# Will this change to a Trainium2 kernel pass its check?

The kernel runs 3 model parts in a row (nomic, lumina, bloom560) on the 8 cores of one Trainium2 chip. It is written with Tile and Bass and kept as a source tree under src/, which a build step joins into one file. The check builds it, runs it in the instruction-level simulator with the race detector on, and compares the outputs with a reference. The source before the change passes.

## The change

~~~diff
--- a/src/bloom/cache.py
+++ b/src/bloom/cache.py
@@ -30,9 +30,12 @@
     rows = "(k p) c -> p k c"
     for i, name in enumerate("qkv"):
         load("b_wqkv", t["b_wqkv"][:, :, 128 * i:128 * (i + 1)], ins[f"bloom560_w_{name}"].rearrange(rows, p=128), after)
-    load("b_wo", t["b_wo"][:, :, :], ins["bloom560_w_o"].rearrange(rows, p=128), after)
     load("b_wu", t["b_wu"][:, :, :], ins["bloom560_w_up"].rearrange(rows, p=128), after)
     load("b_wd", t["b_wd"][:, :, :], ins["bloom560_w_down"].rearrange(rows, p=128), after)
+def out_projection(core, after):
+    view = core.ins["bloom560_w_o"].rearrange("(k p) c -> p k c", p=128)
+    for k in (0, 4):
+        core.stream.load("b_wo", core.t["b_wo"][:, k:k + 4, :], view[:, k:k + 4, :], after)
 def vectors(core):
     ins, p = core.ins, core.params
     for name in ("g_a", "b_a", "g_m", "b_m", "b_q", "b_k", "b_v", "b_o", "b_up"):
--- a/src/bloom/config.py
+++ b/src/bloom/config.py
@@ -8,7 +8,7 @@
     "bloom560_w_q": (None, ABH), "bloom560_w_k": (None, ABH), "bloom560_w_v": (None, ABH),
     "bloom560_b_q": (ABH,), "bloom560_b_k": (ABH,), "bloom560_b_v": (ABH,),
     "bloom560_k_past": (None, ABH, None, None), "bloom560_v_past": (None, ABH, None, None),
-    "bloom560_w_o": (None, ABH), "bloom560_b_o": (ABH,), "bloom560_slope": (ABH,),
+    "bloom560_slope": (ABH,),
     "bloom560_w_up": (None, ABH), "bloom560_b_up": (ABH,), "bloom560_w_down": (ABH, None),
 }
 
--- a/src/bloom/flow.py
+++ b/src/bloom/flow.py
@@ -1,4 +1,5 @@
 from src.bloom import attention as b_att
+from src.bloom import cache as b_cache
 from src.bloom import out as b_out
 from src.bloom import qkv as b_qkv
 def pause(n):
@@ -10,15 +11,15 @@
     yield from b_qkv.project(core)
     b_att.bias(core)
     yield from b_att.scores(core)
+    b_cache.out_projection(core, [core.pe.mark()])
     yield from pause(4)
     yield from b_att.mix(core)
     came = b_att.share(core, exchange)
-    yield from pause(10)
-    came = b_out.project(core, exchange, came)
-    yield from pause(13)
-    yield from b_out.ffn(core, came)
+    yield from pause(14)
+    yield from b_out.project(core, came)
+    yield from b_out.ffn(core)
     yield
     came = b_out.parts(core, exchange)
-    yield from pause(12)
+    yield from pause(14)
     core.y2 = b_out.total(core, came)
 
--- a/src/bloom/out.py
+++ b/src/bloom/out.py
@@ -2,22 +2,27 @@
 from src.common.mm import accumulate
 from src.bloom.config import B, D, FT, KD
 from src.bloom.norm import norm
-def project(core, exchange, came):
+def project(core, came):
     t, v, pe = core.t, core.nc.vector, core.nc.tensor
     bank = core.side.next()
-    ps = bank.take(pe)[:, 0:B]
+    ps = bank.take(pe)[:, 0:KD * B].rearrange("p (m b) -> p m b", b=B)
     core.stream.need(pe, "b_wo")
     came.wait(pe)
-    done = core.pe.by(accumulate(core, ps, [(t["b_wo"][:, k, :], t["b_mixes"][:, k, :]) for k in range(KD)]))
+    for m in range(KD):
+        inst = accumulate(core, ps[:, m, :], [(t["b_wo"][:, k, 128 * m:128 * (m + 1)], t["b_mixes"][:, k, :]) for k in range(KD)])
+        if m % 2 and m < KD - 1:
+            yield
+    done = core.pe.by(inst)
+    yield
     done.wait(v)
-    mark = core.dve.by(v.tensor_scalar_add(t["b_y"][:, :], ps, core.params.col("b_b_o")))
+    bias = core.params.col("b_b_o", 0, KD).unsqueeze(2).to_broadcast([128, KD, B])
+    mark = core.dve.by(v.tensor_add(t["b_y"][:, :, :], ps, bias))
     bank.give(mark)
-    return exchange.post("b_y", lambda r: [(to, t["b_ys"][:, r, :], t["b_y"][:, :]) for to in range(8)], [mark])
-def ffn(core, came):
+    mark.wait(v)
+    core.dve.by(v.tensor_add(t["b_x"][:, :, :], t["b_x"][:, :, :], t["b_y"][:, :, :])).wait(v)
+def ffn(core):
     t, v, pe = core.t, core.nc.vector, core.nc.tensor
-    came.wait(v)
     x = t["b_x"]
-    core.dve.by(v.tensor_add(x[:, :, :], x[:, :, :], t["b_ys"][:, :, :])).wait(v)
     yield from norm(core, x, "b_g_m", "b_b_m")
     bank = core.side.next()
     ps = bank.take(pe)[:, 0:FT * B].rearrange("p (m b) -> p m b", b=B)
--- a/src/bloom/plan.py
+++ b/src/bloom/plan.py
@@ -15,14 +15,13 @@
     a.take("b_P", [128, PAST + 4], BF16)
     Region(core, F1, WO, (L_FFN, END)).take("b_wd", [128, FT, D], BF16)
     c = Region(core, F2 + 6144 + 3072 + 6528, P, (L_FFN, END))
-    c.take("b_wo", [128, KD, 128], BF16)
+    Region(core, KEYS, F1, (B_FFN, END)).take("b_wo", [128, KD, D], BF16)
     c.take("b_parts", [128, D], BF16)
     s = core.t["spare"]
     s.life = (L_FFN, END)
     r = core.t["small"]
     r.life = (N_PREP, END)
     r.take("b_mixes", [128, KD, B], BF16)
-    r.take("b_ys", [128, KD, B], F32)
     s.take("b_xT", [128, KD, B], BF16)
     s.take("b_x", [128, KD, B], F32)
     s.take("b_c", [128, KD, B], F32)
@@ -39,7 +38,7 @@
     s.take("b_PT", [128, 4, 128], BF16)
     s.take("b_mix", [128, B], BF16)
     s.take("b_mid", [128, 2, B], F32)
-    s.take("b_y", [128, B], F32)
+    s.take("b_y", [128, KD, B], F32)
     s.take("b_pre", [128, FT, B], F32)
     s.take("b_hid", [128, FT, B], BF16)
     s.take("b_bias", [1, D], BF16)
--- a/src/lumina/ffn.py
+++ b/src/lumina/ffn.py
@@ -9,8 +9,8 @@
         self.core, self.view, self.slot = core, {}, {}
         self.kept = Ring(Slot(t[f"l_kept{i}"]) for i in range(2))
         self.ring = Ring(Slot(t[f"l_unit{i}"]) for i in range(10))
-        head = [("g", 0), ("u", 0), ("g", 1), ("u", 1), ("d", 0), ("d", 1)]
-        self.order = head + [(n, j) for j in range(2, FT // 2) for n in "gu"] + [("d", j) for j in range(2, FT // 2)]
+        head = [("g", 2), ("u", 2), ("g", 0), ("u", 0), ("g", 1), ("d", 0), ("d", 1), ("u", 1)]
+        self.order = head + [(n, j) for j in range(3, FT // 2) for n in "gu"] + [("d", j) for j in range(2, FT // 2)]
     def load(self, count, after=()):
         first = ((self.core.pid >> 1) & 3) * 2
         for name, j in self.order[:count]:
--- a/src/lumina/flow.py
+++ b/src/lumina/flow.py
@@ -41,21 +41,23 @@
     x2 = l_out.project(core, arrived)
     marks = l_out.normalize(core, x2)
     came, next_came = l_out.share(core, exchange, marks)
-    ready = l_out.join(core, came, next_came)
+    blocks, next_ready = l_out.join(core, came, next_came)
     b_att.prepare(core)
     core.stream.hold(came)
     core.l_units.load(3, core.now())
     b_att.loads(core)
     b_cache.weights(core, [*core.now(), y_came.left])
     l_ffn.start(core)
-    core.warm(core.banks.slot[7], 8)
-    for m in (ready, *marks):
+    core.warm(core.banks.slot[7], 6)
+    for m in (blocks, *marks):
         m.wait(pe)
+    l_ffn.hidden(core, core.l_units, (4, 5))
+    next_ready.wait(pe)
     l_ffn.hidden(core, core.l_units, range(EARLY))
     parts_came = l_ffn.early(core, exchange, core.dve.mark())
     steps = bloom.layer(core, exchange, parts_came, next_came)
     between = lambda: next(steps, None)
-    hid = l_ffn.hidden(core, core.l_units, range(EARLY, FT), between)
+    hid = l_ffn.hidden(core, core.l_units, range(6, FT), between)
     for q in range(len(PIECES)):
         bank, came = l_ffn.down(core, exchange, core.l_units, q, hid, between)
         l_fin.piece(core, exchange, q, bank, came)
--- a/src/lumina/out_proj.py
+++ b/src/lumina/out_proj.py
@@ -78,9 +78,9 @@
     return came, next_came
 def join(core, came, next_came):
     t, v = core.t, core.nc.vector
-    mark = core.dve.by(v.tensor_copy(t["l_H"][:, :, 0:BLOCK], t["l_h2T_own"][:, :, :]))
+    core.dve.by(v.tensor_copy(t["l_H"][:, :, 0:BLOCK], t["l_h2T_own"][:, :, :]))
     came.wait(v)
-    core.dve.by(v.tensor_copy(t["l_H"][:, :, BLOCK:2 * BLOCK], t["l_h2T"][:, :, :]))
+    blocks = core.dve.by(v.tensor_copy(t["l_H"][:, :, BLOCK:2 * BLOCK], t["l_h2T"][:, :, :]))
     next_came[0].wait(v)
-    return core.dve.by(v.tensor_copy(t["l_H"][:, :, 2 * BLOCK:], t["l_h2b"][:, :, :]))
+    return blocks, core.dve.by(v.tensor_copy(t["l_H"][:, :, 2 * BLOCK:], t["l_h2b"][:, :, :]))
 
--- a/src/nomic/flow.py
+++ b/src/nomic/flow.py
@@ -36,28 +36,31 @@
     core.warm(core.banks.slot[4], 8)
     core.ident_ready.wait(pe)
     turn = core.banks.ring(6, 7)
-    prep.turn_x(core, turn, range(5))
+    prep.turn_x(core, turn)
+    came = prep.share_x(core, exchange, [core.dve.mark(), core.act.mark()])
     ready = prep.tables(core)
-    prep.turn_x(core, turn, range(5, 10))
     bulk(core, core.pe.mark())
     prep.turn_tables(core, turn, ready)
     core.cast()
     core.mark_all(pe, v)
     rope = Rope(core, core.t["n_rope_at"], UNIT, "halves", core.banks.ring(0, 1), core.banks.ring(2, 3))
     core.stream.need(pe, "w_kA", "w_qA", "w_B")
-    jobs = [n_qkv.keys_a(core, c) for c in range(4)] + [n_qkv.queries_a(core, c) for c in range(2)] + [n_qkv.single_b(core, c) for c in range(4)]
-    vring = core.banks.ring(4, 5)
-    for i, job in enumerate(jobs):
-        rope.run(job)
-        if i > 1:
-            n_qkv.value(core, vring, i - 2)
+    kinds = {"k": n_qkv.keys_a, "q": n_qkv.queries_a, "s": n_qkv.single_b}
+    vring, tiles = core.banks.ring(4, 5), iter(range(10))
+    for i, (kind, chunk) in enumerate(("k0", "k1", "q0", "q1", "s0", "s1", "k2", "k3", "s2", "s3")):
+        if i == 6:
+            came.wait(pe)
+        rope.run(kinds[kind](core, int(chunk)))
+        if i not in (0, 6):
+            n_qkv.value(core, vring, next(tiles))
     rope.flush()
-    for kt in (8, 9):
+    for kt in tiles:
         n_qkv.value(core, vring, kt)
     core.dve.mark().wait(pe)
     padded.wait(pe)
     core.pin_table()
-    n_in.ffn(core, core.now())
+    came.left.wait(v)
+    n_in.ffn(core, [*core.now(), came.left])
     l_in.modulation(core)
     att = n_att.bound(core)
     att.begin((0, 1), [lambda: l_prep.spread(core)])
--- a/src/nomic/inputs.py
+++ b/src/nomic/inputs.py
@@ -2,16 +2,12 @@
 from src.common.heads import columns
 from src.nomic.config import D, MAIN, REST
 def early(core):
-    t, load, pid = core.t, core.stream.load, core.pid
-    sides = (pid & 1, (pid + 1) & 1)
-    for side, h in enumerate(sides):
-        mains = _side(core.ins["nomic_x"][256:, :], h, 4).rearrange("i p c -> p i c")
-        for i in (0, 2):
-            load(f"x{5 * side + i}", t["n_x_nat"][:, 5 * side + i:5 * side + i + 2, 0:D], mains[:, i:i + 2, :])
-        load(f"x{5 * side + 4}", t["n_x_nat"][:, 5 * side + 4, 0:D], _side(core.ins["nomic_x"][0:256, :], h, 1)[0])
-        if side == 0:
-            _projections(core, pid, ("w_kA", "w_qA"))
-    _projections(core, pid, ("w_B", "w_v"))
+    t, load, h = core.t, core.stream.load, core.pid & 1
+    mains = _side(core.ins["nomic_x"][256:, :], h, 4).rearrange("i p c -> p i c")
+    for i in (0, 2):
+        load(f"x{i}", t["n_x_nat"][:, i:i + 2, 0:D], mains[:, i:i + 2, :])
+    load("x4", t["n_x_nat"][:, 4, 0:D], _side(core.ins["nomic_x"][0:256, :], h, 1)[0])
+    _projections(core, core.pid, ("w_kA", "w_qA", "w_B", "w_v"))
 def _side(rows, h, tiles):
     return rows.rearrange("(two i p) c -> two i p c", two=2, i=tiles)[bass.ds(h, 1)].squeeze(0)
 def tables(core):
--- a/src/nomic/plan.py
+++ b/src/nomic/plan.py
@@ -30,7 +30,7 @@
     a.take("n_rs_main", [128, D], BF16, (N_FFN, N_FIN))
     a.take("n_rs_rest", [REST, D], BF16, (N_FFN, N_FIN))
     e = Region(core, F1, F2 + 1024, (N_PREP, N_QKV))
-    e.take("n_xT", [128, KD, T], BF16)
+    e.take("n_xT", [128, 2, KD, OWN], BF16)
     e.take("n_tabT", [128, 2, T], BF16)
     core.t["n_rope_at"] = Region(core, e.at, e.at + 4608, (N_QKV, N_QKV))
     e.take("n_x_nat", [128, 10, D + 256], BF16, (N_PREP, N_PREP))
--- a/src/nomic/prep.py
+++ b/src/nomic/prep.py
@@ -2,12 +2,10 @@
 from src.common.core import BF16
 from src.common.mm import transposes
 from src.nomic.config import BLOCK, D, KD, MAIN, REST
-def _places(tensor, tile):
-    side, i = divmod(tile, 5)
-    at = 4 * BLOCK * side
-    if i < 4:
-        return tensor[:, :, at + BLOCK * i:at + BLOCK * i + MAIN]
-    return tensor[:, :, at:at + 4 * BLOCK].rearrange("p k (i j) -> p k i j", j=BLOCK)[:, :, :, MAIN:]
+def _places(side, tile):
+    if tile < 4:
+        return side[:, :, BLOCK * tile:BLOCK * tile + MAIN]
+    return side.rearrange("p k (i j) -> p k i j", j=BLOCK)[:, :, :, MAIN:]
 def _moved(core, on_dve, out, in_, done):
     if on_dve:
         done.wait(core.nc.vector)
@@ -20,17 +18,19 @@
         out = x[:, :, D + 128 * n:D + 128 * (n + 1)].rearrange("p t (r c) -> p t r c", c=32)
         core.dve.by(v.tensor_copy(out, cs[:, n, :, :].unsqueeze(2).to_broadcast([128, 10, 4, 32])))
     return core.dve.mark()
-def turn_x(core, ring, tiles):
+def turn_x(core, ring):
     t, pe = core.t, core.nc.tensor
-    for tile in tiles:
-        core.stream.need(pe, f"x{tile - tile % 5 % 2 if tile % 5 < 4 else tile}")
+    for tile in range(5):
+        core.stream.need(pe, f"x{tile - tile % 2}")
         bank = ring.next()
         ps = half_words(bank.take(pe))[:, 0:D].rearrange("p (k c) -> p k c", c=128)
         done = core.pe.by(transposes(core, [(ps[:, k, :], t["n_x_nat"][:, tile, 128 * k:128 * (k + 1)]) for k in range(KD)]))
-        out = _places(t["n_xT"], tile)
-        src = ps if tile % 5 < 4 else ps.rearrange("p k (i j) -> p k i j", j=REST)
-        bank.give(_moved(core, tile % 2 == 0, out, src, done))
+        src = ps if tile < 4 else ps.rearrange("p k (i j) -> p k i j", j=REST)
+        bank.give(_moved(core, tile % 2 == 0, _places(t["n_xT"][:, 0, :, :], tile), src, done))
         core.warm(core.banks.slot[4], 2)
+def share_x(core, exchange, marks):
+    xT = core.t["n_xT"]
+    return exchange.post("n_xT", lambda r: [(r ^ 1, xT[:, 1, :, :], xT[:, 0, :, :])], marks)
 def turn_tables(core, ring, ready):
     t, pe = core.t, core.nc.tensor
     ready.wait(pe)
--- a/src/nomic/qkv.py
+++ b/src/nomic/qkv.py
@@ -5,7 +5,8 @@
 def _job(core, cols, chunk, stack, dests):
     t = core.t
     span = slice(UNIT * chunk, UNIT * (chunk + 1))
-    pairs = [(t["n_wqkv"][:, k, cols], t["n_xT"][:, k, span]) for k in range(KD)]
+    at = UNIT * (chunk % 2)
+    pairs = [(t["n_wqkv"][:, k, cols], t["n_xT"][:, chunk // 2, k, at:at + UNIT]) for k in range(KD)]
     tab = t["n_tabT"]
     stack = stack and t[stack][:, span]
     return Job(pairs, tab[:, 0, span], tab[:, 1, span], stack, [(r, 64, d[0:64, h, span]) for r, d, h in dests])
@@ -21,6 +22,7 @@
     core.stream.need(pe, "w_v")
     bank = ring.next()
     ps = bank.take(pe)[:, 0:64 * HEADS]
-    done = core.pe.by(accumulate(core, ps, [(t["n_xT"][:, k, 128 * kt:128 * (kt + 1)], t["n_wqkv"][:, k, 384:576]) for k in range(KD)]))
+    side, at = kt // 5, 128 * (kt % 5)
+    done = core.pe.by(accumulate(core, ps, [(t["n_xT"][:, side, k, at:at + 128], t["n_wqkv"][:, k, 384:576]) for k in range(KD)]))
     bank.give(core.on_act(t["n_V"][:, kt, :, 0:64], ps.rearrange("p (h e) -> p h e", e=64), "Copy", (done,)))
 
~~~

## Review

The change moves nomic x sharing to an exchange, enlarges b_wo, and reorders lumina loads. Which files does src/ hold, so that the memory, exchange and stream code can be opened?

~~~text
$ wc -l src/*
     1 src/NAME
    98 src/bloom/attention.py
    39 src/bloom/cache.py
    13 src/bloom/config.py
    23 src/bloom/flow.py
    31 src/bloom/norm.py
    58 src/bloom/out.py
    49 src/bloom/plan.py
    35 src/bloom/qkv.py
   206 src/build.py
    25 src/common/arena.py
   161 src/common/attention.py
    23 src/common/banks.py
    51 src/common/consts.py
    43 src/common/core.py
    83 src/common/exchange.py
    41 src/common/glu.py
     8 src/common/heads.py
     7 src/common/layout.py
    12 src/common/mm.py
    24 src/common/norms.py
    37 src/common/params.py
    88 src/common/rope.py
    36 src/common/sems.py
     1 src/common/stages.py
    21 src/common/stream.py
    20 src/common/topology.py
    30 src/lumina/attention.py
    16 src/lumina/config.py
    84 src/lumina/ffn.py
    25 src/lumina/finish.py
    63 src/lumina/flow.py
    60 src/lumina/fold.py
    29 src/lumina/handover.py
    30 src/lumina/inputs.py
    27 src/lumina/mod.py
    85 src/lumina/out_proj.py
    76 src/lumina/plan.py
    23 src/lumina/prep.py
    27 src/lumina/qkv.py
     8 src/main.py
    33 src/nomic/attention.py
    16 src/nomic/config.py
    59 src/nomic/ffn.py
    25 src/nomic/finish.py
   105 src/nomic/flow.py
    47 src/nomic/inputs.py
    66 src/nomic/out_proj.py
    57 src/nomic/plan.py
    52 src/nomic/prep.py
    25 src/nomic/qkv.py
    47 src/schedule.py
  2349 total
~~~

The last result listed the files of src/, among them src/common/exchange.py with 83 lines. How does exchange.post send, count and wait, and what does came.left stand for?

~~~text
$ cat -n src/common/exchange.py | sed -n '1,80p'
1	from concourse import bass
2	from src.common.sems import Mark
3	from src.common.topology import RANKS, address, die, engine_masks, rank_of
4	ROWS = 4
5	def _ones(masks):
6	    return sum(bin(m).count("1") for m in masks)
7	def _start(ap):
8	    return ap.start_partition() if str(ap.space).endswith("SB") or "SBUF" in str(ap.space) else 0
9	def _pieces(dst, src, engine, engines):
10	    at = (_start(dst) or _start(src)) // ROWS
11	    runs = sorted(range(engine, src.shape[0] // ROWS, engines), key=lambda j: ((at + j) >> 4, (at + j) & 7))
12	    first = len(runs) * engine // 16 % len(runs)
13	    return [([src[ROWS * j:ROWS * (j + 1)]], dst[ROWS * j:ROWS * (j + 1)]) for j in runs[first:] + runs[:first]]
14	class Post:
15	    def __init__(self, count, left, moves, after, near_only):
16	        self.count, self.left, self.after, self.near_only = count, left, after, near_only
17	        self.moves = [moves(r) for r in range(RANKS)]
18	        self._spread(16)
19	        if not self._even():
20	            self._spread(min(_ones([m]) for masks in self.masks for m in masks))
21	            assert self._even(), (self.came, self.own)
22	        count.n += max(self.came)
23	        left.n += max(self.own)
24	        self.mark = Mark(count, count.n)
25	        self.mark.left = Mark(left, left.n)
26	    def _spread(self, most):
27	        self.masks = [engine_masks(r, [(m[0], m[2].shape[0] // ROWS) for m in self.moves[r]], most, self.near_only) for r in range(RANKS)]
28	        self.own = [_ones(masks) for masks in self.masks]
29	        self.came = [0] * RANKS
30	        for moves, masks in zip(self.moves, self.masks):
31	            for (to, _, _), mask in zip(moves, masks):
32	                self.came[to] += _ones([mask])
33	    def _even(self):
34	        return len(set(self.came) - {0}) == 1 and len(set(self.own) - {0}) == 1
35	    def emit(self, pool, arm):
36	        r = rank_of(arm)
37	        for m in self.after:
38	            pool.wait_ge(m.count.sem, m.n)
39	        batch = []
40	        for (to, dst, src), mask in sorted(zip(self.moves[r], self.masks[r]), key=lambda m: die(m[0][0]) == die(r)):
41	            pa = address(arm, to)
42	            to_core = dict(rid=pa.rid, pnc=pa.pnc, write_sem=self.count.sem)
43	            if len(self.moves[r]) > 1:
44	                batch.append(bass.RemoteDMATransfer(dma_engine_mask=mask, srcs=[src], dsts=[bass.Dst(dst, **to_core)]))
45	                continue
46	            engines = [e for e in range(16) if mask >> e & 1]
47	            for i, e in enumerate(engines):
48	                pieces = [(s, [bass.Dst(d, **to_core)]) for s, d in _pieces(dst, src, i, len(engines))]
49	                batch.append(bass.RemoteDMATransfer(dma_engine_mask=1 << e, pieces=pieces))
50	        if batch:
51	            pool.remote_dma_fused(batch, local_sem=self.left.sem)
52	        else:
53	            pool.sem_inc(self.left.sem, max(self.own))
54	        if not self.came[r]:
55	            pool.sem_inc(self.count.sem, max(self.came))
56	class Chore:
57	    def __init__(self, count, build, after):
58	        self.count, self.build, self.after = count, build, after
59	        count.n += 1
60	        self.mark = Mark(count, count.n)
61	    def emit(self, pool, arm):
62	        for m in self.after:
63	            pool.wait_ge(m.count.sem, m.n)
64	        self.build(pool).then_inc(self.count.sem, 1)
65	class Exchange:
66	    def __init__(self, core):
67	        self.core, self.items = core, []
68	    def post(self, name, moves, after=(), near_only=False):
69	        p = Post(self.core.count(name), self.core.count(name + "_left"), moves, list(after), near_only)
70	        self.items.append(p)
71	        return p.mark
72	    def chore(self, build, after=()):
73	        c = Chore(self.core.pool, build, list(after))
74	        self.items.append(c)
75	        return c.mark
76	    def emit(self):
77	        pool = self.core.nc.gpsimd
78	        counts = {id(p.left): p.left for p in self.items if isinstance(p, Post)}
79	        for arm in pool.switch_core_id(n=256):
80	            for item in self.items:
~~~

The Post class showed that left counts the sends of a core and came the arrivals. The file list named src/bloom/plan.py with 49 lines. Where do b_wo, b_wd, b_parts and the key area lie before the change?

~~~text
$ cat -n src/bloom/plan.py | sed -n '1,49p'
1	from src.common.arena import Region
2	from src.common.core import BF16, F32
3	from src.common.layout import F1, F2, KEYS, P, P_WORK, S, WO
4	from src.common.stages import B_ATT, B_FFN, END, L_FFN, L_OUT, L_QKV, N_FIN, N_PREP
5	from src.bloom.config import B, D, FT, KD, PAST
6	def place(core):
7	    Region(core, KEYS, F1, (L_QKV, B_ATT)).take("b_KT", [128, B, PAST], BF16)
8	    Region(core, P, P + 16384, (L_OUT, B_ATT)).take("b_V", [128, B, 2, 256], BF16)
9	    Region(core, WO, F2, (N_FIN, N_FIN)).take("b_K", [128, B, 2, 256], BF16)
10	    Region(core, P_WORK, P_WORK + 6144, (L_FFN, END)).take("b_wqkv", [128, KD, 384], BF16)
11	    a = Region(core, P_WORK + 9216, S, (L_FFN, END))
12	    a.take("b_wu", [128, KD, 128 * FT], BF16)
13	    a.take("b_scores", [128, PAST + 4], F32)
14	    a.take("b_alibi", [128, PAST], F32)
15	    a.take("b_P", [128, PAST + 4], BF16)
16	    Region(core, F1, WO, (L_FFN, END)).take("b_wd", [128, FT, D], BF16)
17	    c = Region(core, F2 + 6144 + 3072 + 6528, P, (L_FFN, END))
18	    c.take("b_wo", [128, KD, 128], BF16)
19	    c.take("b_parts", [128, D], BF16)
20	    s = core.t["spare"]
21	    s.life = (L_FFN, END)
22	    r = core.t["small"]
23	    r.life = (N_PREP, END)
24	    r.take("b_mixes", [128, KD, B], BF16)
25	    r.take("b_ys", [128, KD, B], F32)
26	    s.take("b_xT", [128, KD, B], BF16)
27	    s.take("b_x", [128, KD, B], F32)
28	    s.take("b_c", [128, KD, B], F32)
29	    s.take("b_sq", [128, KD, B], F32)
30	    s.take("b_h", [128, KD, B], BF16)
31	    s.take("b_mom", [128, 3, B], F32)
32	    s.take("b_qkv", [128, 3, B], F32)
33	    s.take("b_Q", [128, B, 32], BF16)
34	    s.take("b_qk", [128, 4, 2, B], F32)
35	    s.take("b_one", [128, 1], F32)
36	    s.take("b_slope", [128, 2], BF16)
37	    s.take("b_stat", [128, 8], F32)
38	    s.take("b_diag", [128, 2, B], F32)
39	    s.take("b_PT", [128, 4, 128], BF16)
40	    s.take("b_mix", [128, B], BF16)
41	    s.take("b_mid", [128, 2, B], F32)
42	    s.take("b_y", [128, B], F32)
43	    s.take("b_pre", [128, FT, B], F32)
44	    s.take("b_hid", [128, FT, B], BF16)
45	    s.take("b_bias", [1, D], BF16)
46	    s.take("b_ones", [1, B], BF16)
47	    e = Region(core, F2 + 6144, F2 + 15744, (B_FFN, END))
48	    e.take("b_part", [B, D], BF16)
49	    e.take("b_out", [B, D], BF16)
~~~

The file list named src/lumina/plan.py with 76 lines. Which lumina tiles lie in the areas KEYS, F1, F2 and WO, and until which stage?

~~~text
$ cat -n src/lumina/plan.py | sed -n '1,76p'
1	from src.common.arena import Region
2	from src.common.core import BF16, F32
3	from src.common.layout import END, F1, F2, FFN_STATE, KEYS, P, P_FOLDED, P_MOD, P_TABLES, P_WORK, S, W, WO
4	from src.common.norms import Moments
5	from src.common.stages import L_ATT, L_FFN, L_FIN, L_OUT, L_QKV, N_ATT, N_FFN, N_FIN, N_OUT, N_PREP, N_QKV
6	from src.lumina.config import BLOCK, D, EARLY, FT, HEADS, KD, KX, MODS, NEXT, PAIR, T
7	def place(core, low):
8	    w = Region(core, W, W + 9 * 6144, (L_QKV, L_FFN))
9	    for i in range(9):
10	        w.take(f"l_kept{i}" if i < 2 else f"l_unit{i - 2}", [128, 3072], BF16)
11	    w = Region(core, FFN_STATE + 18432, F2, (L_FFN, L_FFN))
12	    for i in range(7, 10):
13	        w.take(f"l_unit{i}", [128, 3072], BF16)
14	    Region(core, WO, F2, (L_QKV, L_OUT)).take("l_wo", [128, KD, D], BF16)
15	    Region(core, P, P_FOLDED, (N_PREP, N_FFN)).take("l_wraw", [128, KD, 3 * 64 * HEADS], BF16)
16	    Region(core, P_FOLDED, P_MOD, (N_FFN, L_QKV)).take("l_wf", [128, KX, 3 * 64 * HEADS], BF16)
17	    Region(core, P_MOD, P_TABLES, (N_PREP, N_OUT)).take("l_wmod", [128, KD, MODS * 128], BF16)
18	    low.take("l_cs", [128, 2, T // 128, 32], BF16)
19	    e = Region(core, P_TABLES, S, (N_PREP, N_ATT))
20	    e.take("l_nat", [128, T // 128, 256], BF16)
21	    Region(core, P_TABLES, S, (N_FFN, L_OUT)).take("l_m2", [128, D], BF16)
22	    e.life = (N_QKV, L_QKV)
23	    e.take("l_tabT", [128, 2, T], BF16)
24	    low.take("l_m5", [128, D], BF16)
25	    Region(core, P_WORK, S, (N_FFN, N_FFN)).take("l_fold", [128, 2, 3 * 64 * HEADS], F32)
26	    Region(core, P_WORK, S, (N_FIN, N_FIN)).take("l_xn", [128, D // 2], BF16)
27	    Region(core, P_MOD, P_WORK, (N_FIN, L_QKV)).take("l_xnT", [128, 8, KX, BLOCK], BF16)
28	    core.t["l_rope_at"] = Region(core, P_WORK, P_TABLES, (L_QKV, L_QKV))
29	    core.t["l_att_at"] = Region(core, P_WORK, P_WORK + 10400, (L_ATT, L_ATT))
30	    o = Region(core, P_WORK, P_WORK + 10400, (L_OUT, L_OUT))
31	    o.take("l_xn2", [128, D], BF16)
32	    o.take("l_gated", [128, 2, D // 4], F32)
33	    Region(core, o.at, S, (L_FIN, L_FIN)).take("l_gated_y", [128, 512], F32)
34	    o.take("l_h2T_own", [128, KD, BLOCK], BF16, (L_OUT, L_FFN))
35	    e = Region(core, P + 16384, P_WORK, (L_OUT, L_FIN))
36	    e.take("l_h2b", [128, KD, NEXT], BF16)
37	    e.take("l_x2b", [128, 8, NEXT], F32)
38	    e.take("l_bparts", [128, 1024], BF16)
39	    e.take("l_x2b_own", [128, 8, NEXT], F32)
40	    e.take("l_h2b_own", [128, KD, NEXT], BF16)
41	    e.life = (L_FFN, L_FIN)
42	    e.take("l_hidb", [128, EARLY, NEXT], BF16)
43	    e.take("l_bpart", [NEXT, 1024], BF16)
44	    e.take("l_silu", [128, 2, PAIR + NEXT], BF16)
45	    core.t["spare"] = e
46	    s = Region(core, S, END, (N_PREP, L_FIN))
47	    s.take("l_scond", [128, KD], BF16)
48	    s.take("l_modc", [128, MODS], F32)
49	    s.take("l_modT", [128, 8, MODS], F32)
50	    s.take("l_plus", [128, 2, KD], F32)
51	    s.take("l_modb", [128, 8 * MODS], BF16)
52	    s.take("l_bias", [128, 2, 3], F32)
53	    s.take("l_vbias", [1, 64 * HEADS], BF16)
54	    s.take("l_ones", [1, 128], BF16)
55	    core.t["l_mo"] = [Moments(s, f"l_mo{i}", 4) for i in range(2)]
56	    core.t["small"] = s
57	    a = Region(core, F2, P, (L_QKV, L_ATT))
58	    a.take("l_KT", [128, HEADS, T], BF16)
59	    a.take("l_QT", [128, HEADS, T], BF16)
60	    a.take("l_V", [128, T // 128, HEADS, 128], BF16)
61	    a.life = (L_ATT, L_OUT)
62	    a.take("l_mixA", [128, T], BF16)
63	    a.take("l_mixB", [64, T], BF16)
64	    Region(core, F1 + 3072, WO, (L_QKV, L_OUT)).take("l_mixT", [128, KD, BLOCK], BF16)
65	    Region(core, F1 + 6144, WO, (L_QKV, L_ATT)).take("l_QA", [128, T], BF16)
66	    Region(core, W + 9 * 6144, KEYS, (L_QKV, L_ATT)).take("l_KA", [128, T], BF16)
67	    b = Region(core, F2, P, (L_OUT, L_FIN))
68	    b.take("l_x2", [128, D], F32)
69	    b.life = (L_OUT, L_FFN)
70	    b.take("l_h2T", [128, KD, BLOCK], BF16)
71	    b.take("l_H", [128, KD, PAIR + NEXT], BF16)
72	    g = Region(core, FFN_STATE, FFN_STATE + 18432, (L_FFN, L_FIN))
73	    g.take("l_rs", [128, D], BF16)
74	    g.take("l_y", [128, D], BF16)
75	    g.take("l_hidT", [128, FT, PAIR], BF16)
76	    g.take("l_part", [128, D], BF16)
~~~

The file list named src/lumina/ffn.py with 84 lines. How do the units, the ring of slots and the hidden function depend on the order list?

~~~text
$ cat -n src/lumina/ffn.py | sed -n '1,80p'
1	from concourse import bass
2	from src.common.glu import copy_out, tile, two_halves
3	from src.common.mm import accumulate
4	from src.common.sems import Ring, Slot
5	from src.lumina.config import BLOCK, EARLY, FT, KD, NEXT, PAIR
6	class Units:
7	    def __init__(self, core):
8	        t = core.t
9	        self.core, self.view, self.slot = core, {}, {}
10	        self.kept = Ring(Slot(t[f"l_kept{i}"]) for i in range(2))
11	        self.ring = Ring(Slot(t[f"l_unit{i}"]) for i in range(10))
12	        head = [("g", 0), ("u", 0), ("g", 1), ("u", 1), ("d", 0), ("d", 1)]
13	        self.order = head + [(n, j) for j in range(2, FT // 2) for n in "gu"] + [("d", j) for j in range(2, FT // 2)]
14	    def load(self, count, after=()):
15	        first = ((self.core.pid >> 1) & 3) * 2
16	        for name, j in self.order[:count]:
17	            slot = (self.kept if name == "d" and j < 2 else self.ring).next()
18	            at = ((first + j) & 7) * 256
19	            if name == "d":
20	                view = slot.view[:, :].rearrange("p (k c) -> p k c", k=2)
21	                src = self.core.ins["lumina_w_down"][bass.ds(at, 256), :].rearrange("(k p) c -> p k c", p=128)
22	            else:
23	                view = slot.view[:, :].rearrange("p (k c) -> p k c", k=KD)
24	                src = self.core.ins["lumina_w_gate" if name == "g" else "lumina_w_up"].rearrange("(k p) c -> p k c", p=128)[:, :, bass.ds(at, 256)]
25	            self.core.stream.load(f"l_{name}{j}", view, src, [*slot.owed, *after])
26	            self.view[name, j], self.slot[name, j] = view, slot
27	        del self.order[:count]
28	    def lhsT(self, name, m):
29	        if m % 2 == 0:
30	            self.core.stream.need(self.core.nc.tensor, f"l_{name}{m // 2}")
31	        return [self.view[name, m // 2][:, k, 128 * (m % 2):128 * (m % 2 + 1)] for k in range(KD)]
32	def start(core):
33	    t = core.t
34	    core.glu_banks = core.banks.ring(4, 5, 6, 7)
35	    core.l_silu = Ring(Slot(t["l_silu"][:, i, :]) for i in range(2))
36	    core.l_gated_y = Slot(t["l_gated_y"])
37	    core.l_down, core.side = core.banks.ring(0, 1), core.banks.ring(2, 3)
38	def hidden(core, units, tiles, between=lambda: None):
39	    t = core.t
40	    for m in tiles:
41	        early = m < EARLY
42	        width = PAIR + NEXT if early else PAIR
43	        dests = [(t["l_hidT"][:, m, :], lambda view: view[:, 0:PAIR])]
44	        if early:
45	            dests.append((t["l_hidb"][:, m, :], lambda view: view[:, PAIR:PAIR + NEXT]))
46	        mark = tile(core, units.lhsT("g", m), units.lhsT("u", m), [t["l_H"][:, k, 0:width] for k in range(KD)], width, core.l_silu, dests, between)
47	        if m % 2:
48	            for name in "gu":
49	                units.slot[name, m // 2].give(core.pe.mark())
50	            units.load(2)
51	    return mark
52	def early(core, exchange, ready):
53	    t, pe = core.t, core.nc.tensor
54	    ready.wait(pe)
55	    core.stream.need(pe, "l_d0", "l_d1")
56	    units = core.l_units.view
57	    mark = two_halves(core, core.side.next(), NEXT, [t["l_hidb"][:, m, :] for m in range(EARLY)],
58	                      lambda cols: [units["d", m // 2][:, m % 2, cols] for m in range(EARLY)], t["l_bpart"])
59	    return exchange.post("l_bparts", lambda r: [(to, t["l_bparts"][NEXT * r:NEXT * (r + 1), :], t["l_bpart"][:, :]) for to in range(8)], [mark])
60	PIECES = ((0, 512), (512, 512), (1024, 384), (1408, 128))
61	def _down(core, units, which, cols, ps, between):
62	    t = core.t
63	    for m in range(0, FT, 4):
64	        core.stream.need(core.nc.tensor, f"l_d{m // 2}", f"l_d{m // 2 + 1}")
65	        pairs = [(t["l_hidT"][:, i, which], units.view["d", i // 2][:, i % 2, cols]) for i in range(m, m + 4)]
66	        inst = accumulate(core, ps, pairs, start=m == 0, stop=m + 4 == FT and which == slice(BLOCK, PAIR))
67	        if m + 4 < FT:
68	            between()
69	    return core.pe.by(inst)
70	def down(core, exchange, units, q, ready, between):
71	    t, pe = core.t, core.nc.tensor
72	    first, n = PIECES[q]
73	    cols = slice(first, first + n)
74	    ready.wait(pe)
75	    bank = core.l_down.next()
76	    ps = bank.take(pe)[:, 0:n]
77	    mark = copy_out(core, True, t["l_part"][:, cols], ps, _down(core, units, slice(BLOCK, PAIR), cols, ps, between))
78	    bank.give(mark)
79	    came = exchange.post(f"l_rs{q}", lambda r: [(r ^ 1, t["l_rs"][:, cols], t["l_part"][:, cols])], [mark])
80	    between()
~~~

The earlier results showed names such as KEYS, F1, P and FFN_STATE without their values. What offsets does layout set?

~~~text
$ grep -rnE . src/common/layout.py
1:LOW, W, A, F1, WO, F2, P, S, END = 16512, 26624, 70400, 101248, 109568, 146432, 169728, 226304, 229368
2:P_FOLDED = P + 13824
3:P_MOD = P_FOLDED + 6912
4:P_WORK = P_MOD + 12288
5:P_TABLES = P_MOD + 27648
6:FFN_STATE = WO
7:KEYS = F1 - 16384
~~~

Units.load passes slot.owed and after to core.stream.load. Hazards to close: which slots the reordered l_units loads fill and after which marks, b_wo over b_KT, spare overflow, n_xT source overwrite, a kept slot's fill. Where is load called and with what count?

~~~text
$ grep -rnE 'l_units|Units\(|\.load\([0-9]|units\.|n_xT|_left|\.left' src
src/schedule.py:16:    for m in (core.pe.mark(), core.dve.mark(), core.pool.mark(), *(c.mark() for name, c in core.counts.items() if name.endswith("_left"))):
src/common/exchange.py:16:        self.count, self.left, self.after, self.near_only = count, left, after, near_only
src/common/exchange.py:25:        self.mark.left = Mark(left, left.n)
src/common/exchange.py:51:            pool.remote_dma_fused(batch, local_sem=self.left.sem)
src/common/exchange.py:53:            pool.sem_inc(self.left.sem, max(self.own))
src/common/exchange.py:69:        p = Post(self.core.count(name), self.core.count(name + "_left"), moves, list(after), near_only)
src/common/exchange.py:78:        counts = {id(p.left): p.left for p in self.items if isinstance(p, Post)}
src/nomic/flow.py:94:    lefts = [main_came.left, rest_came.left, *(m.left for m in arrived)]
src/nomic/flow.py:97:    core.l_units = l_ffn.Units(core)
src/nomic/flow.py:102:    core.l_units.load(7, [fed, *lefts])
src/nomic/flow.py:104:    core.l_units.load(2, [*core.kt_ready, *lefts])
src/nomic/plan.py:33:    e.take("n_xT", [128, KD, T], BF16)
src/nomic/qkv.py:8:    pairs = [(t["n_wqkv"][:, k, cols], t["n_xT"][:, k, span]) for k in range(KD)]
src/nomic/qkv.py:24:    done = core.pe.by(accumulate(core, ps, [(t["n_xT"][:, k, 128 * kt:128 * (kt + 1)], t["n_wqkv"][:, k, 384:576]) for k in range(KD)]))
src/nomic/prep.py:30:        out = _places(t["n_xT"], tile)
src/lumina/handover.py:28:    far = exchange.post("l_xnT_far", moves((4, 5, 6, 7)), [first.left])
src/lumina/flow.py:47:    core.l_units.load(3, core.now())
src/lumina/flow.py:49:    b_cache.weights(core, [*core.now(), y_came.left])
src/lumina/flow.py:54:    l_ffn.hidden(core, core.l_units, range(EARLY))
src/lumina/flow.py:58:    hid = l_ffn.hidden(core, core.l_units, range(EARLY, FT), between)
src/lumina/flow.py:60:        bank, came = l_ffn.down(core, exchange, core.l_units, q, hid, between)
src/lumina/ffn.py:46:        mark = tile(core, units.lhsT("g", m), units.lhsT("u", m), [t["l_H"][:, k, 0:width] for k in range(KD)], width, core.l_silu, dests, between)
src/lumina/ffn.py:49:                units.slot[name, m // 2].give(core.pe.mark())
src/lumina/ffn.py:50:            units.load(2)
src/lumina/ffn.py:56:    units = core.l_units.view
src/lumina/ffn.py:65:        pairs = [(t["l_hidT"][:, i, which], units.view["d", i // 2][:, i % 2, cols]) for i in range(m, m + 4)]
src/lumina/out_proj.py:18:        m.left.wait(v)
~~~

The loads 7, 2 and 3 fill the slots in the new order just as before. The diff loads b_wo after core.pe.mark() set behind scores. Which engines read b_KT in src/bloom/attention.py, and is the last such read counted in the mark?

~~~text
$ cat -n src/bloom/attention.py | sed -n '1,80p'
1	import numpy as np
2	from concourse import mybir
3	from src.common.banks import half_words
4	from src.common.mm import accumulate, transposes
5	from src.bloom.config import B, PAST, SCALE
6	TOP, SUM, INV, NEW, SLOPE = range(5)
7	def prepare(core):
8	    t, v = core.t, core.nc.vector
9	    core.dve.by(v.memset(t["b_Q"][:, :, :], 0.0))
10	    core.dve.by(v.memset(t["b_qk"][:, :, :, :], 0.0))
11	    core.dve.by(v.memset(t["b_one"][:, :], 1.0))
12	    core.dve.by(v.memset(t["b_ones"][:, :], 1.0))
13	def loads(core):
14	    t = core.t
15	    key = 4 * np.arange(128)[None, :] + np.arange(4)[:, None]
16	    table = core.nc.inline_tensor((PAST - key).reshape(1, PAST).astype(np.float32))
17	    after = core.now()
18	    core.stream.load("b_alibi", t["b_alibi"][:, :], table[:, :].to_broadcast([128, PAST]), after)
19	    core.stream.load("b_slope", t["b_slope"][:, :], core.ins["bloom560_slope"].unsqueeze(0).to_broadcast([128, 2]), after)
20	def bias(core):
21	    t, v, heads = core.t, core.nc.vector, core.c["spread_f32"]
22	    core.stream.need(v, "b_alibi", "b_slope")
23	    slope = t["b_stat"][:, SLOPE:SLOPE + 1]
24	    core.dve.by(v.tensor_mul(slope, t["b_slope"][:, 0:1], heads[:, 0:1])).wait(v)
25	    core.dve.by(v.scalar_tensor_tensor(slope, t["b_slope"][:, 1:2], heads[:, 64:65], slope, core.alu.mult, core.alu.add)).wait(v)
26	    core.dve.by(v.tensor_scalar_mul(slope, slope, -1.0)).wait(v)
27	    core.dve.by(v.tensor_scalar_mul(t["b_alibi"][:, :], t["b_alibi"][:, :], slope))
28	def scores(core):
29	    t, v, pe = core.t, core.nc.vector, core.nc.tensor
30	    core.dve.mark().wait(v)
31	    q, k = t["b_qkv"][:, 0, :], t["b_qkv"][:, 1, :]
32	    flat = t["b_Q"][:, :, :].rearrange("p b c -> p (b c)")
33	    for h in range(2):
34	        rows = slice(64 * h, 64 * (h + 1))
35	        core.dve.by(v.tensor_copy(flat[rows, B * h:B * h + 33 * (B - 1) + 1:33], q[rows, :]))
36	        four = lambda view: view[rows, :].unsqueeze(1).to_broadcast([64, 4, B])
37	        ready = core.dve.by(v.tensor_mul(t["b_qk"][rows, :, h, :], four(q), four(k)))
38	    bank, small = core.side.next(), core.side.next()
39	    ps = bank.take(pe)
40	    ready.wait(pe)
41	    for m in core.kt_ready:
42	        m.wait(pe)
43	    for i in range(4):
44	        for c in range(4):
45	            accumulate(core, ps[32 * c:32 * (c + 1), :], [(t["b_Q"][:, 4 * c + i, :], t["b_KT"][:, 4 * c + i, :])], start=i == 0, stop=i == 3)
46	    new = small.take(pe)[:, 0:1]
47	    done = core.pe.by(accumulate(core, new, [(t["b_qk"][:, :, :, :].rearrange("p c h b -> p (c h b)"), t["b_one"][:, :])]))
48	    yield
49	    stat, sc = t["b_stat"], t["b_scores"]
50	    done.wait(v)
51	    core.dve.by(v.scalar_tensor_tensor(sc[:, 0:PAST], ps, SCALE, t["b_alibi"][:, :], core.alu.mult, core.alu.add))
52	    mark = core.dve.by(v.tensor_scalar_mul(sc[:, PAST:PAST + 1], new, SCALE))
53	    bank.give(mark)
54	    small.give(mark)
55	    mark.wait(v)
56	    top = core.dve.by(v.tensor_reduce(stat[:, TOP:TOP + 1], sc[:, 0:PAST + 1], mybir.AxisListType.X, mybir.AluOpType.max, negate=True))
57	    done = core.on_act(t["b_P"][:, 0:PAST + 1], sc[:, 0:PAST + 1], "Exp", (top,), bias=stat[:, TOP:TOP + 1], accum_out=stat[:, SUM:SUM + 1])
58	    done.wait(v)
59	    core.dve.by(v.reciprocal(stat[:, INV:INV + 1], stat[:, SUM:SUM + 1])).wait(v)
60	    core.dve.by(v.tensor_mul(stat[:, NEW:NEW + 1], t["b_P"][:, PAST:PAST + 1], stat[:, INV:INV + 1])).wait(v)
61	    for i, col in enumerate((INV, NEW)):
62	        core.dve.by(v.tensor_scalar_mul(t["b_diag"][:, i, :], core.c["pick_f32"], stat[:, col:col + 1]))
63	    core.p_ready = done
64	def mix(core):
65	    t, v, pe = core.t, core.nc.vector, core.nc.tensor
66	    bank = core.side.next()
67	    ps = half_words(bank.take(pe))[:, 0:512].rearrange("p (j r) -> p j r", r=128)
68	    core.p_ready.wait(pe)
69	    done = core.pe.by(transposes(core, [(ps[:, j, :], t["b_P"][:, 128 * j:128 * (j + 1)]) for j in range(4)]))
70	    yield
71	    done.wait(v)
72	    turned = core.dve.by(v.tensor_copy(t["b_PT"][:, :, :], ps))
73	    bank.give(turned)
74	    bank = core.side.next()
75	    ps = bank.take(pe)
76	    core.stream.need(pe, "b_V")
77	    turned.wait(pe)
78	    spread = ps[:, 64:64 + 2 * B]
79	    accumulate(core, spread, [(core.c["spread_f32"], t["b_diag"][:, :, :].rearrange("p i b -> p (i b)"))])
80	    for part in range(4):
~~~

Scores marks its b_KT reads. The removal of the b_y exchange and the new pauses move the writes of b_part. How does src/bloom/out.py go from hidden to b_part and b_parts, and after which waits?

~~~text
$ cat -n src/bloom/out.py | sed -n '1,58p'
1	from src.common.glu import two_halves
2	from src.common.mm import accumulate
3	from src.bloom.config import B, D, FT, KD
4	from src.bloom.norm import norm
5	def project(core, exchange, came):
6	    t, v, pe = core.t, core.nc.vector, core.nc.tensor
7	    bank = core.side.next()
8	    ps = bank.take(pe)[:, 0:B]
9	    core.stream.need(pe, "b_wo")
10	    came.wait(pe)
11	    done = core.pe.by(accumulate(core, ps, [(t["b_wo"][:, k, :], t["b_mixes"][:, k, :]) for k in range(KD)]))
12	    done.wait(v)
13	    mark = core.dve.by(v.tensor_scalar_add(t["b_y"][:, :], ps, core.params.col("b_b_o")))
14	    bank.give(mark)
15	    return exchange.post("b_y", lambda r: [(to, t["b_ys"][:, r, :], t["b_y"][:, :]) for to in range(8)], [mark])
16	def ffn(core, came):
17	    t, v, pe = core.t, core.nc.vector, core.nc.tensor
18	    came.wait(v)
19	    x = t["b_x"]
20	    core.dve.by(v.tensor_add(x[:, :, :], x[:, :, :], t["b_ys"][:, :, :])).wait(v)
21	    yield from norm(core, x, "b_g_m", "b_b_m")
22	    bank = core.side.next()
23	    ps = bank.take(pe)[:, 0:FT * B].rearrange("p (m b) -> p m b", b=B)
24	    core.stream.need(pe, "b_wu")
25	    core.h_ready.wait(pe)
26	    for m in range(FT):
27	        accumulate(core, ps[:, m, :], [(t["b_wu"][:, k, 128 * m:128 * (m + 1)], t["b_h"][:, k, :]) for k in range(KD)])
28	    done = core.pe.by(core.last_matmul)
29	    yield
30	    done.wait(v)
31	    bias = core.params.col("b_b_up", 0, FT).unsqueeze(2).to_broadcast([128, FT, B])
32	    mark = core.dve.by(v.tensor_add(t["b_pre"][:, :, :], ps, bias))
33	    bank.give(mark)
34	    core.hid_ready = core.on_act(t["b_hid"][:, :, :], t["b_pre"][:, :, :], "Gelu_apprx_tanh", (mark,))
35	def parts(core, exchange):
36	    t, pe = core.t, core.nc.tensor
37	    core.stream.need(pe, "b_wd")
38	    core.hid_ready.wait(pe)
39	    mark = two_halves(core, core.side.next(), B, [t["b_hid"][:, m, :] for m in range(FT)],
40	                      lambda cols: [t["b_wd"][:, m, cols] for m in range(FT)], t["b_part"])
41	    return exchange.post("b_parts", lambda r: [(to, t["b_parts"][B * r:B * (r + 1), :], t["b_part"][:, :]) for to in range(8)], [mark])
42	def total(core, came):
43	    t, v, pe = core.t, core.nc.vector, core.nc.tensor
44	    core.stream.need(pe, "b_bias")
45	    came.wait(pe)
46	    marks = []
47	    for j in range(2):
48	        cols = slice(512 * j, 512 * (j + 1))
49	        bank = core.side.next()
50	        ps = bank.take(pe)[0:B, :]
51	        accumulate(core, ps, [(core.c["stack16"], t["b_parts"][:, cols])], stop=False)
52	        for i in range(4):
53	            k = 4 * j + i
54	            pe.matmul(ps[:, 128 * i:128 * (i + 1)], lhsT=t["b_x"][:, k, :], rhs=core.c["ident_f32"], start=False, stop=False, skip_group_check=True)
55	        core.pe.by(accumulate(core, ps, [(t["b_ones"][:, :], t["b_bias"][:, cols])], start=False)).wait(v)
56	        marks.append(core.dve.by(v.tensor_copy(t["b_out"][:, cols], ps)))
57	        bank.give(marks[-1])
58	    return marks
~~~

The plan of the spare area needs the value of NEXT and EARLY. What does src/lumina/config.py set?

~~~text
$ grep -rnE . src/lumina/config.py
1:T, D, FF, E = 1024, 1536, 4096, 64
2:KD, KX = D // 128, D // 256
3:HEADS = 3
4:BLOCK, PAIR = 128, 256
5:NEXT, EARLY = 16, 4
6:UNIT = 512
7:FT = FF // 2 // 128
8:QUARTER = D // 4
9:MODS = 9
10:EPS = 1e-06
11:ABH = ("core_a", "core_b", "hbm")
12:SHARDS = {
13:    "lumina_w_mod": (None, ABH), "lumina_b_mod": (ABH,),
14:    "lumina_w_q": (None, ABH), "lumina_w_k": (None, ABH), "lumina_w_v": (None, ABH),
15:    "lumina_w_gate": (None, "hbm"), "lumina_w_up": (None, "hbm"), "lumina_w_down": ("hbm", None),
16:}
~~~

The sum of the spare area ends below its bound. b_part lies over l_h2T, and b_out runs past it into l_H, so b_out has to be written behind the last read of the l_H bytes it covers. Where in the glu tile do the between calls stand, and what do two_halves and copy_out wait for?

~~~text
$ cat -n src/common/glu.py | sed -n '1,41p'
1	from src.common.mm import accumulate
2	def tile(core, gate, up, rhs, width, silu, dests, between=lambda: None):
3	    pe, v = core.nc.tensor, core.nc.vector
4	    banks, done = [core.glu_banks.next(), core.glu_banks.next()], []
5	    for bank, weights in zip(banks, (gate, up)):
6	        ps = bank.take(pe)[:, 0:width]
7	        shaped = ps if len(rhs[0].shape) == 2 else ps.rearrange("p (a b) -> p a b", b=rhs[0].shape[-1])
8	        pairs = list(zip(weights, rhs))
9	        half = len(pairs) // 2
10	        accumulate(core, shaped, pairs[:half], stop=False)
11	        between()
12	        done.append(core.pe.by(accumulate(core, shaped, pairs[half:], start=False)))
13	        between()
14	    s = silu.next()
15	    s.take(core.nc.scalar)
16	    act = core.on_act(s.view[:, 0:width], banks[0].view[:, 0:width], "Silu", (done[0],))
17	    banks[0].give(act)
18	    done[1].wait(v)
19	    act.wait(v)
20	    for out, pick in dests:
21	        mark = core.dve.by(v.tensor_mul(out, pick(s.view[:, 0:width]), pick(banks[1].view[:, 0:width])))
22	    banks[1].give(mark)
23	    s.give(mark)
24	    return mark
25	def two_halves(core, bank, rows, lhsT, weights, out):
26	    pe, v = core.nc.tensor, core.nc.vector
27	    ps = bank.take(pe)
28	    halves = [(ps[32 * j:32 * j + rows, :], weights(slice(512 * j, 512 * (j + 1)))) for j in range(2)]
29	    for k, a in enumerate(lhsT):
30	        for half, w in halves:
31	            accumulate(core, half, [(a, w[k])], start=k == 0, stop=k == len(lhsT) - 1)
32	    core.pe.by(core.last_matmul).wait(v)
33	    for j, (half, _) in enumerate(halves):
34	        mark = core.dve.by(v.tensor_copy(out[:, 512 * j:512 * (j + 1)], half))
35	    bank.give(mark)
36	    return mark
37	def copy_out(core, on_act, out, ps, done):
38	    if on_act:
39	        return core.on_act(out, ps, "Copy", (done,))
40	    done.wait(core.nc.vector)
41	    return core.dve.by(core.nc.vector.tensor_copy(out, ps))
~~~

The glu tile calls between four times per tile, so ten tiles give 40 calls. b_out, which overlaps l_H, is written in total, behind parts; if parts comes after the hidden tiles, so does total. In the bloom generators, how many yields stand before b_out.parts?

~~~text
$ grep -rnE 'yield|def |pause|post\(|side\.next' src/bloom
src/bloom/norm.py:4:def _average(core, src, out):
src/bloom/norm.py:6:    bank = core.side.next()
src/bloom/norm.py:10:    yield
src/bloom/norm.py:15:def norm(core, x, gain, bias):
src/bloom/norm.py:20:    yield from _average(core, x, mom[:, 0, :])
src/bloom/norm.py:23:    yield from _average(core, sq, mom[:, 1, :])
src/bloom/norm.py:31:        yield
src/bloom/flow.py:4:def pause(n):
src/bloom/flow.py:6:        yield
src/bloom/flow.py:7:def layer(core, exchange, parts_came, next_came):
src/bloom/flow.py:8:    yield from pause(20)
src/bloom/flow.py:9:    yield from b_qkv.gather_x(core, parts_came, next_came[1])
src/bloom/flow.py:10:    yield from b_qkv.project(core)
src/bloom/flow.py:12:    yield from b_att.scores(core)
src/bloom/flow.py:13:    yield from pause(4)
src/bloom/flow.py:14:    yield from b_att.mix(core)
src/bloom/flow.py:16:    yield from pause(10)
src/bloom/flow.py:18:    yield from pause(13)
src/bloom/flow.py:19:    yield from b_out.ffn(core, came)
src/bloom/flow.py:20:    yield
src/bloom/flow.py:22:    yield from pause(12)
src/bloom/plan.py:6:def place(core):
src/bloom/attention.py:7:def prepare(core):
src/bloom/attention.py:13:def loads(core):
src/bloom/attention.py:20:def bias(core):
src/bloom/attention.py:28:def scores(core):
src/bloom/attention.py:38:    bank, small = core.side.next(), core.side.next()
src/bloom/attention.py:48:    yield
src/bloom/attention.py:64:def mix(core):
src/bloom/attention.py:66:    bank = core.side.next()
src/bloom/attention.py:70:    yield
src/bloom/attention.py:74:    bank = core.side.next()
src/bloom/attention.py:87:        yield
src/bloom/attention.py:96:def share(core, exchange):
src/bloom/attention.py:98:    return exchange.post("b_mix", lambda r: [(to, t["b_mixes"][:, r, :], t["b_mix"][:, :]) for to in range(8)], [core.mix_ready])
src/bloom/cache.py:5:def _keys(ap, first, count, h):
src/bloom/cache.py:7:def load_keys(core, after):
src/bloom/cache.py:11:def turn(core, banks, two):
src/bloom/cache.py:23:def values(core, after):
src/bloom/cache.py:27:def weights(core, after):
(60 lines in all)
~~~

The 40 calls are fewer than the pauses of 20, 4 and 14 plus the yields before parts. Does the changed kernel pass the check on 8 cores?

## Verdict

1. The change fetches the sibling half of n_xT by a post, loads the whole w_o into KEYS, drops the b_y exchange, and runs lumina tiles 4 and 5 first.
2. n_xT: the post waits for the DVE and ACT marks of turn_x. Side 1 is read from job k2 and value tile 5 on, both behind came.wait(pe). DVE and the n_in.ffn loads wait for came.left. The code that later writes F1 was not read; a race there is unlikely.
3. b_wo: 8 x 1024 x 2 = 16384 bytes fill KEYS to F1. PE reads b_KT in scores (attention.py 45), and done at line 47 is in the mark that the load awaits. b_parts starts at F2 + 15744, where l_H ends; peers write it after b_mix, which was shared after each core's attention.
4. Units: loads of 7, 2 and 3 fill ring slots 0-4, 5-6 and 7-9 and both kept slots, as before. Tiles 4 and 5 free slots 0 and 1, which g5 and u5 then take, so ring order holds.
5. The heaviest risk is b_out over l_H; b_part lies over l_h2T, which DVE copies in join. Ten tiles give 4 x 10 = 40 between calls; the yields before parts are at least 20 + 1 + 4 + 2 + 14 + 4 + 4 = 49, so parts, and total with b_out after it, come behind the last l_H read.
6. Tiles 4 and 5 read 256 columns, which blocks covers; next_ready guards the rest. The spare area has 16640 bytes and holds about 15456.

Forecast: passes.

## The check

~~~text
tile_stack_nomic_lumina_bloom560.py: 50 modules, 2205 lines
Relative error of output 0 in the simulator: 4.426e-03
Relative error of output 1 in the simulator: 5.023e-03
Relative error of output 2 in the simulator: 6.404e-03
1 passed
~~~

## What the pass rests on

The check showed one pass, with relative errors of 4.426e-03, 5.023e-03 and 6.404e-03. The sibling half of n_xT now comes by a post in place of a load, and came.wait(pe) guards its reads. Does the check fail once that wait is gone?

The wait came.wait(pe) at job 6 in src/nomic/flow.py orders the sibling core's remote write of n_xT side 1 before the matmuls of jobs k2, k3, s2 and s3 and of value tiles 5 to 9. The wait came.left.wait(v) follows only the own outgoing transfer and stands behind these reads. Without the wait on PE nothing that was read orders arrival and read, so the run should end with a race on n_xT, or with a read of unwritten bytes if the transfer is still under way.

~~~diff
--- a/src/nomic/flow.py
+++ b/src/nomic/flow.py
@@ -48,8 +48,6 @@
     kinds = {"k": n_qkv.keys_a, "q": n_qkv.queries_a, "s": n_qkv.single_b}
     vring, tiles = core.banks.ring(4, 5), iter(range(10))
     for i, (kind, chunk) in enumerate(("k0", "k1", "q0", "q1", "s0", "s1", "k2", "k3", "s2", "s3")):
-        if i == 6:
-            came.wait(pe)
         rope.run(kinds[kind](core, int(chunk)))
         if i not in (0, 6):
             n_qkv.value(core, vring, next(tiles))
~~~

The build should succeed and the simulator should stop, likely with RaceCondition on n_xT, between the remote write of side 1 and a PE matmul; an uninitialized read of n_xT is the less likely form.

~~~text
tile_stack_nomic_lumina_bloom560.py: 50 modules, 2203 lines
E   concourse.bass_interp.WorkerFailure: Worker process crashed during simulation: 1 (exit code 1), 2 (exit code 1), 3 (exit code 1), 4 (exit code 1), 5 (exit code 1), 6 (exit code 1), 7 (exit code 1), 8 (exit code 1)
E   Worker 1 raised RuntimeError: Attempt to read data for sbuf tensor timed_kernel/n_xT_120 (id: 32) accessed memory that's uninitialized [len(self.mem_ids) = 195]
E   caused by RuntimeError: in instruction I-672: OpDebugInfo(OpDebugInfoData { op_name: None, tensorizer_id: None, filename: Some("tile_stack_nomic_lumina_bloom560.py"), lineno: Some(323), bass_funcname: Some("common_mm__accumulate"), kernel_name: Some("test_tile_stack_nomic_lumina_bloom560:timed_kernel"), 
E   (The other workers' errors are in this exception's `raised`, and on stderr.)
1 failed
~~~

## Why

In src/nomic/flow.py, came.wait(pe) at job 6 stands before k2, the first job that reads side 1 of n_xT, the half that the post in src/nomic/prep.py fills from rank r ^ 1. With that wait the kernel passed; with it removed, worker 1 reported uninitialized memory in n_xT, at an accumulate instruction. The runs do not isolate came.left, the b_wo load mark, the order of the lumina units or the bloom pauses.

The forecast for the removal ranked RaceCondition as likelier; the printed error is the uninitialized read.

In the source before the change and in the version that passed, PE reads b_mixes and b_parts, and n_xT side 1 where it is sent, behind came.wait(pe); taking that wait from n_xT made the check fail.

Read before the verdict: src/common/exchange.py:1-80, src/bloom/plan.py:1-49, src/lumina/plan.py:1-76, src/lumina/ffn.py:1-80, src/bloom/attention.py:1-80, src/bloom/out.py:1-58, src/common/glu.py:1-41.
